# Will this change to a Trainium2 kernel pass its check?

The kernel runs 3 model parts in a row (bitnet, griffin, tinyllama) on the 8 cores of one Trainium2 chip. It is written with Tile and Bass and kept as a source tree under src/, which a build step joins into one file. The check builds it, runs it in the instruction-level simulator with the race detector on, and compares the outputs with a reference. The source before the change passes.

## The change

~~~diff
--- a/src/bitnet/down.py
+++ b/src/bitnet/down.py
@@ -1,29 +1,34 @@
-from src.bitnet.blocks import halves, hid_landing, mine, parts, size, tail_landing
+from src.bitnet.blocks import hid_landing, mine, parts, size, tail_landing
 from src.bitnet.config import FF_BLOCKS, TOKENS
 from src.common.dims import ALU, CORES, P
 from src.common.matmul import Turns, accumulate
-def group(k, g, ready=lambda: None):
+def pieces(k, g, ready=lambda: None):
     nc, ar, n = k.nc, k.ar, size(g)
     x2, y = parts(ar.sb("b_x2"), g), parts(ar.sb("b_y"), g)
     hid, tail = hid_landing(k, g), tail_landing(k, g)
-    h, ht = ar.sb("b_hidh")[:, :, :, halves(g)], ar.sb("b_hidth")[:, :, halves(g)]
     inner = [slice(i * n, (i + 1) * n) for i in range(FF_BLOCKS)]
-    for i, at in enumerate(inner):
-        nc.vector.tensor_copy(h[:, i], hid[:, :, at][:, :, mine(k, n)])
-    nc.vector.tensor_copy(ht, tail[:, :, mine(k, n)])
-    for j in range(3):
-        if j == 2:
-            pairs = [(ar.sb("b_wdx")[:, r, i, :], h[:, i, r, :]) for i in range(FF_BLOCKS) for r in range(CORES)]
-            pairs += [(ar.sb("b_wdtx")[:, r, :], ht[:, r, :]) for r in range(CORES)]
-        else:
-            cols = slice(j * P, j * P + P)
-            pairs = [(ar.sb("b_wd")[:, r, i, cols], hid[:, r, at]) for i, at in enumerate(inner) for r in range(CORES)]
-            pairs += [(ar.sb("b_wdt")[:, r, cols], tail[:, r, :]) for r in range(CORES)]
+    def halved():
+        h, ht = ar.sb(f"b_hidh{g}"), ar.sb(f"b_hidth{g}")
+        for i, at in enumerate(inner):
+            nc.vector.tensor_copy(h[:, i], hid[:, :, at][:, :, mine(k, n)])
+        nc.vector.tensor_copy(ht[:], tail[:, :, mine(k, n)])
+        out = [(ar.sb("b_wdx")[:, r, i, :], h[:, i, r, :]) for i in range(FF_BLOCKS) for r in range(CORES)]
+        return out + [(ar.sb("b_wdtx")[:, r, :], ht[:, r, :]) for r in range(CORES)]
+    def full(j):
+        cols = slice(j * P, j * P + P)
+        out = [(ar.sb("b_wd")[:, r, i, cols], hid[:, r, at]) for i, at in enumerate(inner) for r in range(CORES)]
+        return out + [(ar.sb("b_wdt")[:, r, cols], tail[:, r, :]) for r in range(CORES)]
+    def block(j):
+        pairs = halved() if j == 2 else full(j)
         ps = ar.bank("b_down", j, (P, n if j < 2 else n // 2), k.f32)
         accumulate(nc, ps[:], pairs)
         nc.vector.tensor_tensor(y[j], ps[:], x2[j], ALU.add)
         if j == 1:
             ready()
+    return [lambda j=j: block(j) for j in range(3)]
+def group(k, g, ready=lambda: None):
+    for piece in pieces(k, g, ready):
+        piece()
 def rows(k):
     ar = k.ar
     turns = Turns(k.nc, ar, "b_rows")
--- a/src/bitnet/plan.py
+++ b/src/bitnet/plan.py
@@ -1,7 +1,7 @@
 from src.bitnet.config import CHUNKS, D, FF_BLOCKS, FF_OWN, FF_TAIL, HALF_T, KV_OWN, OWN, PIECES, RUN, T, TOKENS
 from src.common.arena import Item
 from src.common.dims import BF, CORES, F32, P
-from src.common.stages import B_ATTN, B_DOWN, B_IN, B_KV, B_OUT, B_Q, B_UP, G_OUT, LOAD, T_OUT
+from src.common.stages import B_ATTN, B_DOWN, B_IN, B_KV, B_OUT, B_Q, B_UP, G_GATE, G_OUT, LOAD, T_OUT
 ITEMS = [
     *(Item(f"b_x{b}_{i}", (m, s.stop - s.start), BF, LOAD, B_IN) for b, (_, m) in enumerate(TOKENS) for i, s in enumerate(PIECES)),
     Item("b_junk", (P, 3, D), BF, B_IN, B_IN),
@@ -26,14 +26,14 @@
     Item("b_wqx", (P, CHUNKS, P), BF, LOAD, B_ATTN),
     Item("b_wo", (P, CHUNKS, 256), BF, LOAD, B_OUT),
     Item("b_wox", (P, CHUNKS, P), BF, LOAD, B_OUT),
-    Item("b_wgu0", (P, 8, 2 * FF_OWN), BF, LOAD, B_UP),
-    Item("b_wgu1", (P, 8, 2 * FF_OWN), BF, LOAD, B_UP),
-    Item("b_wgu2", (P, 4, 2 * FF_OWN), BF, LOAD, B_UP),
-    Item("b_wgut", (P, CHUNKS, P), BF, B_ATTN, B_UP),
-    Item("b_wd", (P, CORES, FF_BLOCKS, 256), BF, B_Q, B_DOWN),
-    Item("b_wdx", (P, CORES, FF_BLOCKS, P), BF, B_OUT, B_DOWN),
-    Item("b_wdt", (FF_TAIL, CORES, 256), BF, B_Q, B_DOWN),
-    Item("b_wdtx", (FF_TAIL, CORES, P), BF, B_OUT, B_DOWN),
+    Item("b_wgu0", (P, 8, 2 * FF_OWN), BF, LOAD, G_GATE),
+    Item("b_wgu1", (P, 8, 2 * FF_OWN), BF, LOAD, G_GATE),
+    Item("b_wgu2", (P, 4, 2 * FF_OWN), BF, LOAD, G_GATE),
+    Item("b_wgut", (P, CHUNKS, P), BF, B_ATTN, G_GATE),
+    Item("b_wd", (P, CORES, FF_BLOCKS, 256), BF, B_Q, G_OUT),
+    Item("b_wdx", (P, CORES, FF_BLOCKS, P), BF, B_OUT, G_OUT),
+    Item("b_wdt", (FF_TAIL, CORES, 256), BF, B_Q, G_OUT),
+    Item("b_wdtx", (FF_TAIL, CORES, P), BF, B_OUT, G_OUT),
     Item("b_krot", (P, 3, 2, P), BF, B_Q, B_Q),
     Item("b_ktmp", (P, 3, 4, 2, 64), BF, B_Q, B_Q),
     Item("b_kT", (P, 2, T), BF, B_Q, B_ATTN),
@@ -46,16 +46,16 @@
     Item("b_soft", (P, 4), F32, B_ATTN, B_ATTN, 6),
     Item("b_mix", (P, OWN), BF, B_ATTN, B_OUT),
     Item("b_mixh", (P, CHUNKS, HALF_T), BF, B_OUT, B_OUT),
-    Item("b_hidh", (P, FF_BLOCKS, CORES, HALF_T), BF, B_UP, B_DOWN),
-    Item("b_hidth", (FF_TAIL, CORES, HALF_T), BF, B_UP, B_DOWN),
-    Item("b_x2", (P, OWN), F32, B_OUT, B_DOWN),
+    *(Item(f"b_hidh{g}", (P, FF_BLOCKS, CORES, n // 2), BF, B_DOWN, G_OUT if g == 2 else B_DOWN) for g, (_, n) in enumerate(TOKENS)),
+    *(Item(f"b_hidth{g}", (FF_TAIL, CORES, n // 2), BF, B_DOWN, G_OUT if g == 2 else B_DOWN) for g, (_, n) in enumerate(TOKENS)),
+    Item("b_x2", (P, OWN), F32, B_OUT, G_OUT),
     Item("b_x2g", (P, OWN), BF, B_OUT, B_UP),
     Item("b_sq", (P, OWN), BF, B_OUT, B_UP),
     Item("b_part", (1, T), F32, B_OUT, B_UP),
-    *(Item(f"b_rstd2_{g}", (P, n), F32, B_UP, B_UP) for g, (_, n) in enumerate(TOKENS)),
-    Item("b_act", (P, 3, P), F32, B_UP, B_UP, 3),
-    *(Item(f"b_hid{g}", (P, FF_BLOCKS * n), BF, B_UP, B_DOWN) for g, (_, n) in enumerate(TOKENS)),
-    *(Item(f"b_hidt{g}", (FF_TAIL, n), BF, B_UP, B_DOWN) for g, (_, n) in enumerate(TOKENS)),
+    *(Item(f"b_rstd2_{g}", (P, n), F32, B_UP, G_GATE if g == 2 else B_UP) for g, (_, n) in enumerate(TOKENS)),
+    Item("b_act", (P, 3, P), F32, B_UP, G_GATE, 3),
+    *(Item(f"b_hid{g}", (P, FF_BLOCKS * n), BF, B_UP, G_OUT if g == 2 else B_DOWN) for g, (_, n) in enumerate(TOKENS)),
+    *(Item(f"b_hidt{g}", (FF_TAIL, n), BF, B_UP, G_OUT if g == 2 else B_DOWN) for g, (_, n) in enumerate(TOKENS)),
     Item("b_y", (P, OWN), BF, B_UP, G_OUT),
     Item("b_yrow", (P, 3, 256), BF, B_DOWN, T_OUT),
     Item("b_yrowx", (64, 3, P), BF, B_DOWN, T_OUT),
--- a/src/bitnet/up.py
+++ b/src/bitnet/up.py
@@ -20,28 +20,33 @@
     for i in range(2):
         src = k.ar.sb(f"b_wgu{part}")[:, :, i * FF_OWN + FF_BLOCKS * P : (i + 1) * FF_OWN]
         k.nc.vector.tensor_copy(k.ar.sb("b_wgut")[:, chunks, 64 * i : 64 * i + FF_TAIL], src)
-def group(k, g, between=lambda: None):
-    nc, ar, n, held = k.nc, k.ar, size(g), None
+def pieces(k, g, between=lambda: None):
+    nc, ar, n, held = k.nc, k.ar, size(g), {}
     acts = moving(x2_landing(k, g), g)
-    for j in range(FF_BLOCKS):
-        ps = [ar.bank("b_up", 2 * (FF_BLOCKS * g + j) + i, (P, n), k.f32) for i in range(2)]
+    def block(j):
+        ps = held[j] = [ar.bank("b_up", 2 * (FF_BLOCKS * g + j) + i, (P, n), k.f32) for i in range(2)]
         for i in range(2):
             accumulate(nc, ps[i][:], [(weight(k, c, i * FF_OWN + j * P), a) for c, a in acts])
             if (j, i) == (0, 0):
                 between()
         if j == 0:
             rstd_sum(k, g)
-            held = ps
-            continue
+            return
         if j == 1:
             rstd_spread(k, g)
-            leave(k, g, 0, held)
+            leave(k, g, 0, held[0])
         leave(k, g, j, ps)
-    k.marks[f"hid_{g}"] = k.ex.gather(hid_landing(k, g), ar.sb(f"b_hid{g}")[:])
-    ps, tail = ar.bank("b_tail", 0, (P, n), k.f32), ar.sb(f"b_hidt{g}")
-    accumulate(nc, ps[:], [(ar.sb("b_wgut")[:, c, :], a) for c, a in acts])
-    square_relu(k, g, tail, tail[:], ps, ps, FF_TAIL, 64)
-    k.ex.gather(tail_landing(k, g), tail[:])
+        if j == FF_BLOCKS - 1:
+            k.marks[f"hid_{g}"] = k.ex.gather(hid_landing(k, g), ar.sb(f"b_hid{g}")[:])
+    def tail():
+        ps, out = ar.bank("b_tail", 0, (P, n), k.f32), ar.sb(f"b_hidt{g}")
+        accumulate(nc, ps[:], [(ar.sb("b_wgut")[:, c, :], a) for c, a in acts])
+        square_relu(k, g, out, out[:], ps, ps, FF_TAIL, 64)
+        k.ex.gather(tail_landing(k, g), out[:])
+    return [lambda j=j: block(j) for j in range(FF_BLOCKS)] + [tail]
+def group(k, g, between=lambda: None):
+    for piece in pieces(k, g, between):
+        piece()
 def leave(k, g, j, ps):
     hid = k.ar.sb(f"b_hid{g}")
     square_relu(k, g, hid, hid[:, j * size(g) : (j + 1) * size(g)], ps[0], ps[1], P)
--- a/src/griffin/down.py
+++ b/src/griffin/down.py
@@ -3,7 +3,7 @@
 from src.griffin.config import FF_BLOCKS, OWN_H, T, TH, slot, tokens
 from src.griffin.up import hidden
 def landing(k, h):
-    return k.ex.view("ex_a", OWN_H, 4096 + h * CORES * OWN_H)
+    return k.ex.view("ex_a", OWN_H, h * CORES * OWN_H)
 def project(k, h):
     nc, ar = k.nc, k.ar
     hid, mine = ar.sb(f"g_hid{h}"), ar.sb(f"g_part{h}")
--- a/src/griffin/gates.py
+++ b/src/griffin/gates.py
@@ -1,6 +1,8 @@
-from src.common.dims import ACT, ALU
-from src.griffin.config import OWN, TH, slot, tokens
-from src.griffin.proj import landed, sums
+from src.common.dims import ACT, ALU, CORES
+from src.griffin.config import OWN_H, TH, slot, tokens
+from src.griffin.proj import landed, sums, u_landing
+def landing(k, h):
+    return k.ex.view("ex_a", OWN_H, h * CORES * OWN_H)
 def run(k, h):
     ar, got = k.ar, {}
     tiles = [ar.next("g_gate") for _ in range(2)]
@@ -9,7 +11,7 @@
         if i % 2:
             gates(k, h, i // 2, tiles[i // 2], got[i - 1], ps)
     blocks = [(ar.sb(w), j) for j in range(2) for w in ("g_wr", "g_wi")]
-    sums(k, f"g_gates{h}", blocks, landed(k.ex.view("ex_b", OWN, 4096), h), leave)
+    sums(k, f"g_gates{h}", blocks, landed(u_landing(k, h)), leave)
     for j in range(2):
         k.nc.scalar.activation(tiles[j][:, 3, :], tiles[j][:, 3, :], ACT.Sqrt, bias=1.0)
         scan(k, h, j, tiles[j])
@@ -34,5 +36,5 @@
     mine = ar.sb("g_mix")[:, slot(h)]
     nc.vector.tensor_tensor(mine[:, j * TH : (j + 1) * TH], trail[:, tokens(h)], ar.sb("g_side")[:, j, tokens(h)], ALU.mult)
     if j == 1:
-        k.marks[f"g_{h}"] = k.ex.gather(k.ex.view("ex_a", OWN)[:, :, slot(h)], mine)
+        k.marks[f"g_{h}"] = k.ex.gather(landing(k, h), mine)
 
--- a/src/griffin/out.py
+++ b/src/griffin/out.py
@@ -1,7 +1,8 @@
 from src.bitnet.blocks import parts
 from src.common import norms
 from src.common.dims import ACT, ALU
-from src.griffin.config import D, EPS, OWN, TH, slot, tokens
+from src.griffin import enter, gates
+from src.griffin.config import D, EPS, TH, slot, tokens
 from src.griffin.proj import landed, sums
 def run(k, h):
     nc, ar = k.nc, k.ar
@@ -13,10 +14,10 @@
         nc.vector.scalar_tensor_tensor(x2, ps[:], k.cols.col("g_b_o", j), y[j], ALU.add, ALU.add)
         nc.vector.tensor_scalar(mine[:, at], x2, k.cols.col("g_g_m", j), None, ALU.mult)
         if j == 1:
-            k.marks[f"x2b_{h}"] = k.ex.gather(k.ex.view("ex_b", OWN)[:, :, slot(h)], mine)
+            k.marks[f"x2b_{h}"] = k.ex.gather(enter.landing(k, h), mine)
         nc.scalar.activation(sq[j], x2, ACT.Square)
     blocks = [(ar.sb("g_wo"), j) for j in range(2)]
-    sums(k, f"g_out{h}", blocks, landed(k.ex.view("ex_a", OWN), h), leave)
+    sums(k, f"g_out{h}", blocks, landed(gates.landing(k, h)), leave)
     part = ar.sb("g_part")[:, tokens(h)]
     norms.partial_sums(nc, ar, part, sq, "g_stat")
     k.ex.stack(ar.sb("ex_p0")[:, tokens(h)], part)
--- a/src/griffin/plan.py
+++ b/src/griffin/plan.py
@@ -8,22 +8,22 @@
     Item("g_wr", (P, CHUNKS, 256), BF, B_UP, G_GATE),
     Item("g_wi", (P, CHUNKS, 256), BF, B_UP, G_GATE),
     Item("g_wo", (P, CHUNKS, 256), BF, B_UP, G_OUT),
-    Item("g_wg", (P, CHUNKS, FF_OWN), BF, B_DOWN, G_UP),
+    Item("g_wg", (P, CHUNKS, FF_OWN), BF, G_OUT, G_UP),
     Item("g_wm", (P, CHUNKS, FF_OWN), BF, B_DOWN, G_UP),
-    Item("g_wd", (P, FF_BLOCKS, D), BF, B_DOWN, G_DOWN),
+    Item("g_wd", (P, FF_BLOCKS, D), BF, G_OUT, G_DOWN),
     Item("g_col", (P, 32), F32, B_UP, G_DOWN),
     Item("g_xg", (P, OWN), BF, B_UP, G_PROJ),
     Item("g_sq", (P, OWN), BF, B_UP, G_OUT),
     Item("g_part", (1, 2 * T), F32, B_UP, G_UP),
-    Item("g_rstd", (P, T), F32, B_DOWN, G_PROJ),
+    Item("g_rstd", (P, T), F32, G_PROJ, G_PROJ),
     Item("g_rstd0", (P, TH), F32, G_UP, G_UP),
     Item("g_rstd1", (P, TH), F32, G_UP, G_UP),
     Item("g_diag", (P, TAPS, 2, P), BF, B_UP, G_PROJ),
     Item("g_pad", (P, 2, T + TAPS - 1), BF, B_UP, G_PROJ),
-    Item("g_tmp", (P, TH), F32, B_DOWN, G_UP, 8),
-    Item("g_side", (P, 2, T), F32, B_DOWN, G_GATE),
-    Item("g_u", (P, 2, T), F32, B_DOWN, G_GATE),
-    Item("g_ub", (P, OWN), BF, B_DOWN, G_GATE),
+    Item("g_tmp", (P, TH), F32, G_PROJ, G_UP, 8),
+    Item("g_side", (P, 2, T), F32, G_PROJ, G_GATE),
+    Item("g_u", (P, 2, T), F32, G_PROJ, G_GATE),
+    Item("g_ub", (P, OWN), BF, G_PROJ, G_GATE),
     Item("g_gate", (P, 6, TH), F32, G_GATE, G_GATE, 4),
     Item("g_trail", (P, 2, T), F32, G_GATE, G_GATE),
     Item("g_mix", (P, OWN), BF, G_GATE, G_OUT),
--- a/src/griffin/proj.py
+++ b/src/griffin/proj.py
@@ -1,9 +1,11 @@
-from src.common.dims import ACT, ALU, P
+from src.common.dims import ACT, ALU, CORES, P
 from src.common.matmul import Sum
-from src.griffin.config import CHUNKS, OWN, TAPS, TH, slot, tokens
+from src.griffin.config import CHUNKS, OWN_H, TAPS, TH, slot, tokens
 from src.griffin.enter import landing, rstd_spread, rstd_sum
-def landed(every, h):
-    return [every[:, c // 2, slot(h)][:, (c % 2) * TH : (c % 2 + 1) * TH] for c in range(CHUNKS)]
+def landed(every):
+    return [every[:, c // 2, (c % 2) * TH : (c % 2 + 1) * TH] for c in range(CHUNKS)]
+def u_landing(k, h):
+    return k.ex.view("ex_b", OWN_H, (2 + h) * CORES * OWN_H)
 def block(w, j, acts):
     return [(w[:, c, j * P : j * P + P], a) for c, a in enumerate(acts)]
 def sums(k, banks, blocks, acts, leave, first=0):
@@ -12,10 +14,9 @@
         Sum(k.nc, ps[:], len(acts)).add(block(w, j, acts))
         leave(i, ps)
 def run(k, h):
-    ar, every, ps = k.ar, landing(k, h), []
-    acts = [every[:, c // 2, (c % 2) * TH : (c % 2 + 1) * TH] for c in range(CHUNKS)]
+    ar, ps = k.ar, []
     steps = [lambda: None, lambda: rstd_sum(k, h), lambda: rstd_spread(k, h), lambda: None]
-    sums(k, f"g_proj{h}", [(ar.sb(w), j) for w in ("g_wu", "g_wy") for j in range(2)], acts, lambda i, p: (ps.append(p), steps[i]()))
+    sums(k, f"g_proj{h}", [(ar.sb(w), j) for w in ("g_wu", "g_wy") for j in range(2)], landed(landing(k, h)), lambda i, p: (ps.append(p), steps[i]()))
     for j in range(2):
         u(k, h, j, ps[j])
     for j in range(2):
@@ -42,7 +43,7 @@
         pad = ar.sb("g_pad")[:, j, :]
         Sum(nc, ps[:, j, :], TAPS).add([(ar.sb("g_diag")[:, i, j, :], pad[:, h * TH + i : h * TH + i + TH]) for i in range(TAPS)])
     nc.scalar.copy(mine, ps[:].rearrange("p j t -> p (j t)"))
-    k.marks[f"u_{h}"] = k.ex.gather(k.ex.view("ex_b", OWN, 4096)[:, :, slot(h)], mine)
+    k.marks[f"u_{h}"] = k.ex.gather(u_landing(k, h), mine)
     nc.vector.tensor_copy(ar.sb("g_u")[:, :, at], ps[:])
 def zero_pad(k):
     k.nc.gpsimd.memset(k.ar.sb("g_pad")[:, :, : TAPS - 1], 0.0)
--- a/src/griffin/up.py
+++ b/src/griffin/up.py
@@ -1,12 +1,13 @@
 from src.common.dims import ACT, ALU
-from src.griffin.config import FF_BLOCKS, OWN, TH
+from src.griffin import enter
+from src.griffin.config import FF_BLOCKS, TH
 from src.griffin.out import rstd_spread, rstd_sum
 from src.griffin.proj import landed, sums
 def hidden(j):
     return slice(j * TH, (j + 1) * TH)
 def run(k, h):
     ar, held = k.ar, []
-    acts = landed(k.ex.view("ex_b", OWN), h)
+    acts = landed(enter.landing(k, h))
     for j in range(FF_BLOCKS):
         sums(k, f"g_up{h}", [(ar.sb(w), j) for w in ("g_wg", "g_wm")], acts, lambda i, ps: held.append(ps), 2 * j)
         if j == 0:
--- a/src/schedule.py
+++ b/src/schedule.py
@@ -1,6 +1,7 @@
 from src.bitnet import attend, down, load, norm_in, out, qkv, up
 from src.common import consts
 from src.common.dims import ACT
+from src.common.weave import Weave
 from src.griffin import down as g_down
 from src.griffin import enter, gates, proj, rates
 from src.griffin import load as g_load
@@ -76,22 +77,28 @@
     tables_of_all(k)
     k.stream.run("g_wu", "g_wy", "g_wr", "g_wi", "g_wo")
     up.group(k, 1)
-    up.group(k, 2)
-    k.stream.run("g_wm", "g_wg")
+    weave = Weave()
+    weave.add(up.pieces(k, 2))
+    k.stream.run("g_wm")
     for h in range(2):
         down.group(k, h, lambda: enter.ready(k, h))
         enter.squares(k, h)
+        weave.fill(h == 0)
     k.nc.scalar.preload_act_table(ACT.Gelu_apprx_tanh)
-def griffin(k):
+    return weave
+def griffin(k, weave):
     proj.run(k, 0)
-    down.group(k, 2)
+    weave.fill(2)
     proj.run(k, 1)
     k.nc.scalar.preload_act_table(ACT.Exp)
-    for h in range(2):
-        gates.run(k, h)
-    k.stream.run("g_wd", after="g_1")
+    gates.run(k, 0)
+    weave.fill(1)
+    gates.run(k, 1)
+    k.stream.run("g_wg", "g_wd", after="g_1")
+    weave.add(down.pieces(k, 2))
     for h in range(2):
         g_out.run(k, h)
+        weave.fill(2)
     k.stream.run("t_k", "t_wk1", "t_wv", "t_wq", "t_v", after="x2b_1")
     down.rows(k)
     for h in range(2):
@@ -120,7 +127,6 @@
     t_out.finish(k)
 def run(k):
     with k.tc.manual_schedule():
-        bitnet(k)
-        griffin(k)
+        griffin(k, bitnet(k))
         tinyllama(k)
 
~~~

## Review

The diff moves the up and down pieces of group 2 through a Weave and calls fill on it from src/schedule.py. In which order do the streams and stages stand in src/schedule.py today?

~~~text
$ cat -n src/schedule.py | sed -n '1,80p'
1	from src.bitnet import attend, down, load, norm_in, out, qkv, up
2	from src.common import consts
3	from src.common.dims import ACT
4	from src.griffin import down as g_down
5	from src.griffin import enter, gates, proj, rates
6	from src.griffin import load as g_load
7	from src.griffin import out as g_out
8	from src.griffin import up as g_up
9	from src.tinyllama import attend as t_attend
10	from src.tinyllama import cache, tables
11	from src.tinyllama import enter as t_enter
12	from src.tinyllama import load as t_load
13	from src.tinyllama import out as t_out
14	from src.tinyllama import qkv as t_qkv
15	def start(k):
16	    nc, stream = k.nc, k.stream
17	    load.gains_in(k)
18	    nc.scalar.preload_act_table(ACT.Exp)
19	    k.read_index(nc.vector)
20	    consts.make(nc, k.ar)
21	    load.clear(k)
22	    stream.run(*(f"b_x{b}_{i}" for i in range(2) for b in range(3)), "b_wkv", "b_rope")
23	    k.read_index(nc.sync, nc.gpsimd)
24	    consts.warm(nc, k.ar, "warm7", 9)
25	    norm_in.gains(k)
26	    consts.warm(nc, k.ar, "warm7", 5)
27	    stream.fine = True
28	    stream.run("b_wqx", "b_wq", "b_wo", "b_wox", "b_xown", "b_xownb", "b_xext")
29	    load.gains(k)
30	    stream.run("b_wgu0", "b_wgu1", "b_wgu2")
31	    later_columns(k)
32	    attend.masks(k)
33	def later_columns(k):
34	    g_load.columns(k)
35	    t_load.columns(k)
36	    k.cols.load("rows", "rows")
37	def tables_of_all(k):
38	    rates.columns(k)
39	    proj.zero_pad(k)
40	    proj.tap_matrices(k)
41	    tables.rotation(k)
42	    tables.masks(k)
43	    tables.zero_queries(k)
44	def first_projections(k):
45	    for g in range(3):
46	        qkv.kv(k, g)
47	    k.read_index(k.nc.scalar)
48	    norm_in.turn_rope(k)
49	    norm_in.rope_tables(k)
50	    heads = [qkv.queries(k, j) for j in (2, 0, 1)]
51	    for i, (sums, products, _) in enumerate(heads):
52	        sums()
53	        products()
54	        if i:
55	            heads[i - 1][2]()
56	        qkv.pick(k, i)
57	    for g in range(2):
58	        qkv.turn_keys(k, g)
59	    heads[2][2]()
60	def bitnet(k):
61	    start(k)
62	    norm_in.stats(k)
63	    norm_in.turn_x(k)
64	    norm_in.rstd(k)
65	    first_projections(k)
66	    attend.run(k, {1: lambda: None, 2: lambda: qkv.turn_keys(k, 2)})
67	    norm_in.residual(k)
68	    k.cols.turn("rows1", "b_s")
69	    k.nc.gpsimd.memset(k.ar.sb("b_wgut")[:], 0.0)
70	    out.run(k)
71	    k.stream.run("b_wd", "b_wdt", "b_wdx", "b_wdtx", after="x2_1")
72	    for part in range(3):
73	        up.pack_tails(k, part)
74	    up.group(k, 0, lambda: out.squares(k, 2))
75	    k.cols.turn("rows", "b_s")
76	    tables_of_all(k)
77	    k.stream.run("g_wu", "g_wy", "g_wr", "g_wi", "g_wo")
78	    up.group(k, 1)
79	    up.group(k, 2)
80	    k.stream.run("g_wm", "g_wg")
~~~

The diff imports Weave from src.common.weave and moves views of ex_a and ex_b. Where in src/ do Weave, ex.view and the ex_a and ex_b tiles stand, and which calls gather or stack into them?

~~~text
$ grep -rnE 'Weave|ex\.view|"ex_[a-z0-9]+|\.gather\(|\.stack\(|_landing|landing\(' src
src/griffin/gates.py:12:    sums(k, f"g_gates{h}", blocks, landed(k.ex.view("ex_b", OWN, 4096), h), leave)
src/griffin/gates.py:37:        k.marks[f"g_{h}"] = k.ex.gather(k.ex.view("ex_a", OWN)[:, :, slot(h)], mine)
src/griffin/down.py:5:def landing(k, h):
src/griffin/down.py:6:    return k.ex.view("ex_a", OWN_H, 4096 + h * CORES * OWN_H)
src/griffin/down.py:16:    k.marks[f"y1_{h}"] = k.ex.scatter(landing(k, h), mine[:])
src/griffin/down.py:19:    got = landing(k, h)
src/griffin/proj.py:15:    ar, every, ps = k.ar, landing(k, h), []
src/griffin/proj.py:45:    k.marks[f"u_{h}"] = k.ex.gather(k.ex.view("ex_b", OWN, 4096)[:, :, slot(h)], mine)
src/griffin/enter.py:5:def landing(k, h):
src/griffin/enter.py:6:    return k.ex.view("ex_b", OWN_H, h * CORES * OWN_H)
src/griffin/enter.py:12:    k.marks[f"y0_{h}"] = k.ex.gather(landing(k, h), mine)
src/griffin/enter.py:18:    k.ex.stack(ar.sb("ex_p1")[:, tokens(h)], part)
src/griffin/enter.py:21:    norms.rstd_sum(k.nc, k.ar, [k.ar.sb("ex_p1")[:, tokens(h)]], k.ar.sb("g_col")[:, at : at + 1], TH, D, EPS, "g_stat")
src/griffin/up.py:9:    acts = landed(k.ex.view("ex_b", OWN), h)
src/griffin/out.py:16:            k.marks[f"x2b_{h}"] = k.ex.gather(k.ex.view("ex_b", OWN)[:, :, slot(h)], mine)
src/griffin/out.py:19:    sums(k, f"g_out{h}", blocks, landed(k.ex.view("ex_a", OWN), h), leave)
src/griffin/out.py:22:    k.ex.stack(ar.sb("ex_p0")[:, tokens(h)], part)
src/griffin/out.py:25:    norms.rstd_sum(k.nc, k.ar, [k.ar.sb("ex_p0")[:, tokens(h)]], k.ar.sb("g_col")[:, at : at + 1], TH, D, EPS, "g_stat")
src/common/weave.py:1:class Weave:
src/common/exchange.py:5:BUFFERS = {"ex_a": (P, 9216, BF), "ex_b": (P, 9216, BF), "ex_t": (48, 2560, BF), "ex_p0": (CORES, 320, F32), "ex_p1": (CORES, 512, F32)}
src/tinyllama/enter.py:12:        k.marks["y1"] = k.ex.gather(k.ex.view("ex_b", 2 * B), ar.sb("t_xg")[:].rearrange("p j b -> p (j b)"))
src/tinyllama/enter.py:15:        k.ex.stack(ar.sb("ex_p1")[:, :B], ar.sb("t_part")[:])
src/tinyllama/enter.py:19:    every = k.ex.view("ex_b", 2 * B).rearrange("p r (j b) -> p (r j) b", j=2)
src/tinyllama/enter.py:21:    nc.vector.tensor_copy(ar.sb("t_mine")[:], ar.sb("ex_p1")[:, at])
src/tinyllama/out.py:7:    k.ex.gather(k.ex.view("ex_b", 4 * NB, MIX_AT), k.ar.sb("t_mixT")[:].rearrange("p m b -> p (m b)"))
src/tinyllama/out.py:10:    mix = k.ex.view("ex_b", 4 * NB, MIX_AT)
src/tinyllama/out.py:18:    k.ex.gather(k.ex.view("ex_b", 2 * B, OUT_AT), y[:].rearrange("p j b -> p (j b)"))
src/tinyllama/out.py:21:    got = k.ex.view("ex_b", 2 * B, OUT_AT)
src/bitnet/down.py:1:from src.bitnet.blocks import halves, hid_landing, mine, parts, size, tail_landing
src/bitnet/down.py:8:    hid, tail = hid_landing(k, g), tail_landing(k, g)
src/bitnet/up.py:1:from src.bitnet.blocks import hid_landing, moving, size, tail_landing, x2_landing
src/bitnet/up.py:25:    acts = moving(x2_landing(k, g), g)
src/bitnet/up.py:40:    k.marks[f"hid_{g}"] = k.ex.gather(hid_landing(k, g), ar.sb(f"b_hid{g}")[:])
src/bitnet/up.py:44:    k.ex.gather(tail_landing(k, g), tail[:])
src/bitnet/attend.py:2:from src.bitnet.blocks import halves, mix_landing, parts, span, whole
src/bitnet/attend.py:72:            k.marks["mix"] = k.ex.gather(mix_landing(k, g), whole(k, "b_mix", g))
src/bitnet/qkv.py:2:from src.bitnet.blocks import halves, kv_landing, mine, size, span
src/bitnet/qkv.py:11:    k.marks["kv"] = k.ex.gather(kv_landing(k, g), own.rearrange("p s n -> p (s n)"))
src/bitnet/qkv.py:16:    copy(every.rearrange("p s (r n) -> p s r n", r=8), kv_landing(k, g).rearrange("p r (s n) -> p s r n", s=2))
src/bitnet/blocks.py:21:def kv_landing(k, g):
(55 lines in all)
~~~

The grep answered: the buffers are set in src/common/exchange.py with ex_a and ex_b of 9216 columns each, and src/bitnet/blocks.py sets the BitNet landings. src/schedule.py line 79 runs up group 2 before line 80 streams. At which columns and in which buffer do x2, hid and tail of each group land?

~~~text
$ cat -n src/bitnet/blocks.py | sed -n '1,60p'
1	from concourse import bass
2	from src.bitnet.config import FF_BLOCKS, FF_TAIL, KV_OWN, TOKENS
3	from src.common.dims import CORES
4	def size(g):
5	    return TOKENS[g][1]
6	def span(g):
7	    a, n = TOKENS[g]
8	    return slice(a, a + n)
9	def halves(g):
10	    a, n = TOKENS[g]
11	    return slice(a // 2, (a + n) // 2)
12	def part(g):
13	    a, n = TOKENS[g]
14	    return slice(5 * a // 2, 5 * (a + n) // 2)
15	def inner(n):
16	    return slice(0, n), slice(n, 2 * n), slice(2 * n, 5 * n // 2)
17	def whole(k, name, g):
18	    return k.ar.sb(name)[:, part(g)]
19	def parts(own, g):
20	    return [own[:, part(g)][:, s] for s in inner(size(g))]
21	def kv_landing(k, g):
22	    name, at = (("ex_a", 7680), ("ex_b", 6400), ("ex_b", 7680))[g]
23	    return k.ex.view(name, 2 * KV_OWN, at, rows=size(g))
24	def mix_landing(k, g):
25	    return k.ex.view("ex_a", 5 * size(g) // 2, 3 * CORES * TOKENS[g][0])
26	def x2_landing(k, g):
27	    return k.ex.view("ex_b", 5 * size(g) // 2, CORES * part(g).start) if g < 2 else k.ex.view("ex_a", 5 * size(g) // 2, 7680)
28	def hid_landing(k, g):
29	    return k.ex.view("ex_a", FF_BLOCKS * size(g), FF_BLOCKS * CORES * TOKENS[g][0])
30	def tail_landing(k, g):
31	    return k.ex.view("ex_t", size(g), CORES * TOKENS[g][0], rows=FF_TAIL)
32	def moving(every, g):
33	    s = inner(size(g))
34	    full = [(2 * r + j, every[:, r, s[j]]) for j in range(2) for r in range(CORES)]
35	    return full + [(16 + q, every[:, q::4, s[2]]) for q in range(4)]
36	def mine(k, n, engine=None):
37	    return bass.ds(k.core(engine or k.nc.vector).half * (n // 2), n // 2)
38	def half_moving(k, every, g, t):
39	    n, copy = size(g), k.nc.vector.tensor_copy
40	    s = inner(n)
41	    for j in range(2):
42	        copy(t[:, j:16:2, :], every[:, :, s[j]][:, :, mine(k, n)])
43	    extra = every.rearrange("p (h q) f -> p h q f", h=2)[:, bass.ds(k.core(k.nc.vector).half, 1), :, s[2]]
44	    copy(t[:, 16:, :], extra.squeeze(1))
45	    return [(c, t[:, c, :]) for cs in (range(0, 16, 2), range(1, 16, 2), range(16, 20)) for c in cs]
~~~

The grep pointed to src/common/exchange.py line 5 for the buffers. How do view, gather, scatter and stack there count arrivals, and does any of them wait until the readers of the old content on other cores are done?

~~~text
$ cat -n src/common/exchange.py | sed -n '1,80p'
1	from src.common.arena import Item
2	from src.common.dims import BF, CORES, F32, GROUPS, P
3	from src.common.stages import LAST, LOAD
4	SENDS = 40
5	BUFFERS = {"ex_a": (P, 9216, BF), "ex_b": (P, 9216, BF), "ex_t": (48, 2560, BF), "ex_p0": (CORES, 320, F32), "ex_p1": (CORES, 512, F32)}
6	ITEMS = [Item(n, (p, c), t, LOAD, LAST) for n, (p, c, t) in BUFFERS.items()]
7	class Exchange:
8	    def __init__(self, tc, stack, arena):
9	        self.tc, self.scope, self.ar = tc, stack, arena
10	        self.bufs = [arena.sb(n)[:] for n in BUFFERS]
11	    def claim(self, buf):
12	        self.bufs.append(buf)
13	    def open(self):
14	        self.cc = self.scope.enter_context(self.tc.collective(replica_groups=GROUPS, shared_outs=self.bufs, sems=SENDS))
15	        self.free = list(self.cc.sems)
16	    def view(self, name, width, at=0, rows=None):
17	        buf = self.ar.sb(name)
18	        n = buf.shape[0] if rows is None else rows
19	        return buf[:n, at : at + CORES * width].rearrange("p (r f) -> p r f", r=CORES)
20	    def _send(self, every, mine, **pattern):
21	        sem = self.free.pop(0)
22	        inc = self.cc.remote_dma_broadcast_einops(every, mine, remote_sem=sem, **pattern)
23	        sent = self.cc.last_trigger
24	        self.cc.wait_inc(sem, inc, acquire=[every])
25	        return sent
26	    def gather(self, every, mine):
27	        return self._send(every, mine, repeat="R p f -> S p R f")
28	    def scatter(self, every, mine):
29	        return self._send(every, mine, rearrange="R p S f -> S p R f")
30	    def stack(self, every, mine):
31	        return self._send(every, mine, repeat="R p f -> S (R p) f")
~~~

The first read ended at src/schedule.py line 80, inside bitnet. Which stages and streams follow there, and which marks do the streams wait for?

~~~text
$ cat -n src/schedule.py | sed -n '80,130p'
80	    k.stream.run("g_wm", "g_wg")
81	    for h in range(2):
82	        down.group(k, h, lambda: enter.ready(k, h))
83	        enter.squares(k, h)
84	    k.nc.scalar.preload_act_table(ACT.Gelu_apprx_tanh)
85	def griffin(k):
86	    proj.run(k, 0)
87	    down.group(k, 2)
88	    proj.run(k, 1)
89	    k.nc.scalar.preload_act_table(ACT.Exp)
90	    for h in range(2):
91	        gates.run(k, h)
92	    k.stream.run("g_wd", after="g_1")
93	    for h in range(2):
94	        g_out.run(k, h)
95	    k.stream.run("t_k", "t_wk1", "t_wv", "t_wq", "t_v", after="x2b_1")
96	    down.rows(k)
97	    for h in range(2):
98	        g_up.run(k, h)
99	        if h == 1:
100	            down.send(k)
101	        g_down.project(k, h)
102	    t_load.double_keys(k)
103	    g_down.collect(k, 0, lambda k, j: None)
104	    g_down.rows(k, 0)
105	    cache.turn_keys(k, range(6))
106	    g_down.collect(k, 1, t_enter.ready)
107	    cache.turn_keys(k, range(6, 12))
108	    k.stream.run("t_wo", after="y1")
109	    k.sinks[0].store(k.outs[0])
110	    k.nc.scalar.preload_act_table(ACT.Exp)
111	def tinyllama(k):
112	    t_enter.mine(k)
113	    t_qkv.run(k)
114	    g_down.rows(k, 1)
115	    g_down.send(k)
116	    k.sinks[1].store(k.outs[1])
117	    t_attend.run(k)
118	    t_out.send_mix(k)
119	    t_out.project(k)
120	    t_out.finish(k)
121	def run(k):
122	    with k.tc.manual_schedule():
123	        bitnet(k)
124	        griffin(k)
125	        tinyllama(k)
~~~

The same grep showed the class Weave in src/common/weave.py line 1, whose fill decides how many pieces run at each point. What do all lines of that file say, so that the order of the pieces can be written out?

~~~text
$ grep -rnE . src/common/weave.py
1:class Weave:
2:    def __init__(self):
3:        self.todo = []
4:    def add(self, pieces):
5:        self.todo += pieces
6:    def fill(self, n=1):
7:        for piece in self.todo[:n]:
8:            piece()
9:        self.todo = self.todo[n:]
10:    def rest(self):
11:        self.fill(len(self.todo))
12:def in_steps(steps, n):
13:    for t in range(n + len(steps) - 1):
14:        for s, step in enumerate(steps):
15:            if 0 <= t - s < n:
16:                step(t - s)
~~~

src/common/weave.py line 7 cuts the list: the fills run 1, 2 and 1 up pieces, then 2 and 1 of the three down pieces. The exchange has no wait for remote readers. How does src/common/arena.py, which src/bitnet/plan.py imports Item from, place and hand out slots and banks across stages?

~~~text
$ cat -n src/common/arena.py | sed -n '1,80p'
1	from dataclasses import dataclass
2	from src.common.dims import row_bytes
3	SBUF_BYTES = 206 * 1024
4	BANK_BYTES = 2048
5	BANKS = 8
6	ALIGN = 64
7	@dataclass(frozen=True)
8	class Item:
9	    name: str
10	    shape: tuple
11	    dtype: object
12	    first: int
13	    last: int
14	    copies: int = 1
15	    def one(self):
16	        return -(-row_bytes(self.shape, self.dtype) // ALIGN) * ALIGN
17	    def bytes(self):
18	        return self.one() * self.copies
19	def pack(items):
20	    placed, offsets = [], {}
21	    for it in sorted(items, key=lambda i: (-i.bytes(), i.first, i.name)):
22	        live = sorted((o, o + n) for o, n, a, b in placed if a <= it.last and it.first <= b)
23	        at = 0
24	        for lo, hi in live:
25	            if lo - at >= it.bytes():
26	                break
27	            at = max(at, hi)
28	        assert at + it.bytes() <= SBUF_BYTES, f"arena: no room for {it.name} at {at}, {it.bytes()} bytes"
29	        assert it.name not in offsets, f"arena: {it.name} is listed twice"
30	        offsets[it.name] = at
31	        placed.append((at, it.bytes(), it.first, it.last))
32	    return offsets
33	class Arena:
34	    def __init__(self, tc, stack, items, banks):
35	        self.items = {it.name: it for it in items}
36	        self.offsets = pack(items)
37	        self.pool = stack.enter_context(tc.sbuf_pool(name="arena", bufs=1))
38	        self.banks = stack.enter_context(tc.psum_pool(name="banks", bufs=1))
39	        self.plan = banks
40	        self.tiles, self.turn, self.made = {}, {}, 0
41	    def _tile(self, it, copy):
42	        self.made += 1
43	        tag = f"{it.name}_{self.made}"
44	        return self.pool.tile(list(it.shape), it.dtype, name=tag, tag=tag, offset=self.offsets[it.name] + copy * it.one())
45	    def sb(self, name):
46	        if name not in self.tiles:
47	            self.tiles[name] = self._tile(self.items[name], 0)
48	        return self.tiles[name]
49	    def next(self, name):
50	        it = self.items[name]
51	        n = self.turn.get(name, 0)
52	        self.turn[name] = n + 1
53	        return self._tile(it, n % it.copies)
54	    def bank(self, name, i, shape, dtype):
55	        k = self.plan[name][i % len(self.plan[name])]
56	        assert k * BANK_BYTES + row_bytes(shape, dtype) <= BANKS * BANK_BYTES, shape
57	        self.made += 1
58	        tag = f"bank{k}_{self.made}"
59	        return self.banks.tile(list(shape), dtype, name=tag, tag=tag, offset=k * BANK_BYTES)
~~~

Open hazards: PSUM banks of b_up, b_tail and b_down held past their stage, memory placed by shortened stage ranges, remote overwrites in ex_a and ex_b, and engine order. Which bank lines and token sizes does src/ declare, and where are the ranges of stages numbered?

~~~text
$ grep -rnE 'Bank|BANKS|banks|^(FF_BLOCKS|TOKENS|T|TH|OWN|OWN_H|HALF_T|PIECES|MIX_AT|OUT_AT|B|NB)\b.*=|B_DOWN, .*=|= range|range\([0-9]+\)$' src
src/main.py:3:from src.bitnet.plan import BANKS as b_banks
src/main.py:6:from src.common.consts import BANKS as WARM
src/main.py:12:from src.griffin.plan import BANKS as g_banks
src/main.py:16:from src.tinyllama.plan import BANKS as t_banks
src/main.py:33:        arena = Arena(tc, stack, consts.items(LAST) + EXCHANGE + BITNET + GRIFFIN + TINYLLAMA, {**WARM, **b_banks, **g_banks, **t_banks})
src/griffin/proj.py:9:def sums(k, banks, blocks, acts, leave, first=0):
src/griffin/proj.py:11:        ps = k.ar.bank(banks, first + i, (P, TH), k.f32)
src/griffin/config.py:1:T, D = 256, 2048
src/griffin/config.py:4:OWN = 2 * T
src/griffin/config.py:5:OWN_H = 2 * TH
src/griffin/config.py:10:FF_BLOCKS = FF_OWN // 128
src/griffin/plan.py:39:BANKS = {
src/common/stages.py:1:LOAD, B_IN, B_KV, B_Q, B_ATTN, B_OUT, B_UP, B_DOWN, G_PROJ, G_GATE, G_OUT, G_UP, G_DOWN, T_QKV, T_ATTN, T_OUT = range(16)
src/common/arena.py:5:BANKS = 8
src/common/arena.py:34:    def __init__(self, tc, stack, items, banks):
src/common/arena.py:38:        self.banks = stack.enter_context(tc.psum_pool(name="banks", bufs=1))
src/common/arena.py:39:        self.plan = banks
src/common/arena.py:56:        assert k * BANK_BYTES + row_bytes(shape, dtype) <= BANKS * BANK_BYTES, shape
src/common/arena.py:59:        return self.banks.tile(list(shape), dtype, name=tag, tag=tag, offset=k * BANK_BYTES)
src/common/consts.py:5:BANKS = {"warm0": (0,), "warm4": (4,), "warm7": (7,)}
src/common/matmul.py:14:    def __init__(self, nc, ar, banks, first=0):
src/common/matmul.py:15:        self.nc, self.ar, self.banks, self.n = nc, ar, banks, first - 1
src/common/matmul.py:18:        return self.ar.bank(self.banks, self.n, shape, BF)
src/tinyllama/config.py:1:B, D = 48, 2048
src/tinyllama/config.py:3:NB = B // 2
src/tinyllama/plan.py:41:BANKS = {
src/tinyllama/out.py:5:MIX_AT, OUT_AT = 5120, 6144
src/bitnet/config.py:1:T, D = 320, 2560
src/bitnet/config.py:4:PIECES = (slice(0, 1024), slice(1024, D))
src/bitnet/config.py:6:TOKENS = ((0, 128), (128, 128), (256, 64))
src/bitnet/config.py:7:HALF_T = T // 2
src/bitnet/config.py:10:OWN = 2 * T + HALF_T
src/bitnet/config.py:14:FF_BLOCKS = FF_OWN // 128
src/bitnet/plan.py:63:BANKS = {
~~~

Arena.bank at src/common/arena.py line 54 makes a new tile at a fixed bank offset each time, and sb keeps one tile per name. The grep pointed to src/griffin/plan.py line 39 for BANKS. Which banks do the g_proj, g_gates, g_out and g_stat names take?

~~~text
$ cat -n src/griffin/plan.py | sed -n '1,60p'
1	from src.common.arena import Item
2	from src.common.dims import BF, CORES, F32, P
3	from src.common.stages import B_DOWN, B_UP, G_DOWN, G_GATE, G_OUT, G_PROJ, G_UP, T_OUT
4	from src.griffin.config import CHUNKS, D, FF_BLOCKS, FF_OWN, OWN, OWN_H, T, TAPS, TH
5	ITEMS = [
6	    Item("g_wu", (P, CHUNKS, 256), BF, B_UP, G_PROJ),
7	    Item("g_wy", (P, CHUNKS, 256), BF, B_UP, G_PROJ),
8	    Item("g_wr", (P, CHUNKS, 256), BF, B_UP, G_GATE),
9	    Item("g_wi", (P, CHUNKS, 256), BF, B_UP, G_GATE),
10	    Item("g_wo", (P, CHUNKS, 256), BF, B_UP, G_OUT),
11	    Item("g_wg", (P, CHUNKS, FF_OWN), BF, B_DOWN, G_UP),
12	    Item("g_wm", (P, CHUNKS, FF_OWN), BF, B_DOWN, G_UP),
13	    Item("g_wd", (P, FF_BLOCKS, D), BF, B_DOWN, G_DOWN),
14	    Item("g_col", (P, 32), F32, B_UP, G_DOWN),
15	    Item("g_xg", (P, OWN), BF, B_UP, G_PROJ),
16	    Item("g_sq", (P, OWN), BF, B_UP, G_OUT),
17	    Item("g_part", (1, 2 * T), F32, B_UP, G_UP),
18	    Item("g_rstd", (P, T), F32, B_DOWN, G_PROJ),
19	    Item("g_rstd0", (P, TH), F32, G_UP, G_UP),
20	    Item("g_rstd1", (P, TH), F32, G_UP, G_UP),
21	    Item("g_diag", (P, TAPS, 2, P), BF, B_UP, G_PROJ),
22	    Item("g_pad", (P, 2, T + TAPS - 1), BF, B_UP, G_PROJ),
23	    Item("g_tmp", (P, TH), F32, B_DOWN, G_UP, 8),
24	    Item("g_side", (P, 2, T), F32, B_DOWN, G_GATE),
25	    Item("g_u", (P, 2, T), F32, B_DOWN, G_GATE),
26	    Item("g_ub", (P, OWN), BF, B_DOWN, G_GATE),
27	    Item("g_gate", (P, 6, TH), F32, G_GATE, G_GATE, 4),
28	    Item("g_trail", (P, 2, T), F32, G_GATE, G_GATE),
29	    Item("g_mix", (P, OWN), BF, G_GATE, G_OUT),
30	    Item("g_x2", (P, OWN), F32, G_OUT, G_DOWN),
31	    Item("g_x2g", (P, OWN), BF, G_OUT, G_UP),
32	    Item("g_part0", (P, CORES, OWN_H), BF, G_UP, G_DOWN),
33	    Item("g_part1", (P, CORES, OWN_H), BF, G_UP, G_DOWN),
34	    Item("g_hid0", (P, FF_BLOCKS * TH), BF, G_UP, G_DOWN),
35	    Item("g_hid1", (P, FF_BLOCKS * TH), BF, G_UP, G_DOWN),
36	    Item("g_y", (P, OWN), BF, G_DOWN, T_OUT),
37	    Item("g_yrow", (P, 2, 256), BF, G_DOWN, T_OUT),
38	]
39	BANKS = {
40	    "g_stat": (5,), "g_conv": (5, 1), "g_proj0": (0, 1, 2, 3), "g_proj1": (4, 6, 7, 0),
41	    "g_gates0": (0, 1, 6, 7), "g_gates1": (2, 3, 4, 0), "g_out0": (1, 6), "g_out1": (2, 3),
42	    "g_up0": (0, 1, 2, 3), "g_up1": (4, 6, 7, 0), "g_down0": (1, 2), "g_down1": (3, 5), "g_sum": (0, 4, 6, 7), "g_rows": (4,),
43	}
~~~

The bank grep pointed to src/bitnet/plan.py line 63 for BANKS, which the diff leaves alone. Which banks do b_up, b_tail, b_down and the statistics take, now that their tiles are made between Griffin tiles?

~~~text
$ cat -n src/bitnet/plan.py | sed -n '1,80p'
1	from src.bitnet.config import CHUNKS, D, FF_BLOCKS, FF_OWN, FF_TAIL, HALF_T, KV_OWN, OWN, PIECES, RUN, T, TOKENS
2	from src.common.arena import Item
3	from src.common.dims import BF, CORES, F32, P
4	from src.common.stages import B_ATTN, B_DOWN, B_IN, B_KV, B_OUT, B_Q, B_UP, G_OUT, LOAD, T_OUT
5	ITEMS = [
6	    *(Item(f"b_x{b}_{i}", (m, s.stop - s.start), BF, LOAD, B_IN) for b, (_, m) in enumerate(TOKENS) for i, s in enumerate(PIECES)),
7	    Item("b_junk", (P, 3, D), BF, B_IN, B_IN),
8	    Item("b_wkv", (P, 2, CHUNKS, KV_OWN), BF, LOAD, B_KV),
9	    Item("b_ga", (CHUNKS // RUN, RUN * P), BF, LOAD, B_IN),
10	    Item("b_ga32", (P, CHUNKS), F32, LOAD, B_IN),
11	    Item("b_kvrow", (P, 3, 2, KV_OWN), BF, B_KV, B_Q),
12	    Item("b_kvall", (P, 3, 2, 640), BF, B_Q, B_Q),
13	    Item("b_kv", (P, 3, 2, 2, P), BF, B_Q, B_ATTN),
14	    Item("b_xown", (P, 2, 256), BF, LOAD, B_ATTN),
15	    Item("b_xownb", (64, 256), BF, LOAD, B_ATTN),
16	    Item("b_xext", (64, 3, P), BF, LOAD, B_ATTN),
17	    Item("b_xT", (P, CHUNKS, T), BF, B_IN, B_ATTN),
18	    Item("b_xres", (P, OWN), F32, B_IN, B_OUT),
19	    Item("b_stat", (P, 16), F32, LOAD, B_DOWN),
20	    Item("b_rope", (P, 2, 3, 64), BF, LOAD, B_Q),
21	    Item("b_rstd", (P, T), F32, B_IN, B_Q),
22	    Item("b_cosq", (P, T), F32, B_IN, B_ATTN),
23	    Item("b_sinq", (P, T), F32, B_IN, B_ATTN),
24	    Item("b_turn", (P, T), BF, B_Q, B_ATTN, 6),
25	    Item("b_wq", (P, CHUNKS, 256), BF, LOAD, B_Q),
26	    Item("b_wqx", (P, CHUNKS, P), BF, LOAD, B_ATTN),
27	    Item("b_wo", (P, CHUNKS, 256), BF, LOAD, B_OUT),
28	    Item("b_wox", (P, CHUNKS, P), BF, LOAD, B_OUT),
29	    Item("b_wgu0", (P, 8, 2 * FF_OWN), BF, LOAD, B_UP),
30	    Item("b_wgu1", (P, 8, 2 * FF_OWN), BF, LOAD, B_UP),
31	    Item("b_wgu2", (P, 4, 2 * FF_OWN), BF, LOAD, B_UP),
32	    Item("b_wgut", (P, CHUNKS, P), BF, B_ATTN, B_UP),
33	    Item("b_wd", (P, CORES, FF_BLOCKS, 256), BF, B_Q, B_DOWN),
34	    Item("b_wdx", (P, CORES, FF_BLOCKS, P), BF, B_OUT, B_DOWN),
35	    Item("b_wdt", (FF_TAIL, CORES, 256), BF, B_Q, B_DOWN),
36	    Item("b_wdtx", (FF_TAIL, CORES, P), BF, B_OUT, B_DOWN),
37	    Item("b_krot", (P, 3, 2, P), BF, B_Q, B_Q),
38	    Item("b_ktmp", (P, 3, 4, 2, 64), BF, B_Q, B_Q),
39	    Item("b_kT", (P, 2, T), BF, B_Q, B_ATTN),
40	    Item("b_qT", (P, 2, T), BF, B_Q, B_ATTN),
41	    Item("b_qx", (P, HALF_T), BF, B_Q, B_ATTN),
42	    Item("b_masks", (64, 2, 192), BF, LOAD, B_IN),
43	    Item("b_maskx", (64, 192), BF, LOAD, B_ATTN),
44	    Item("b_p", (P, T), BF, B_ATTN, B_ATTN, 6),
45	    Item("b_pT", (P, 3, P), BF, B_ATTN, B_ATTN, 3),
46	    Item("b_soft", (P, 4), F32, B_ATTN, B_ATTN, 6),
47	    Item("b_mix", (P, OWN), BF, B_ATTN, B_OUT),
48	    Item("b_mixh", (P, CHUNKS, HALF_T), BF, B_OUT, B_OUT),
49	    Item("b_hidh", (P, FF_BLOCKS, CORES, HALF_T), BF, B_UP, B_DOWN),
50	    Item("b_hidth", (FF_TAIL, CORES, HALF_T), BF, B_UP, B_DOWN),
51	    Item("b_x2", (P, OWN), F32, B_OUT, B_DOWN),
52	    Item("b_x2g", (P, OWN), BF, B_OUT, B_UP),
53	    Item("b_sq", (P, OWN), BF, B_OUT, B_UP),
54	    Item("b_part", (1, T), F32, B_OUT, B_UP),
55	    *(Item(f"b_rstd2_{g}", (P, n), F32, B_UP, B_UP) for g, (_, n) in enumerate(TOKENS)),
56	    Item("b_act", (P, 3, P), F32, B_UP, B_UP, 3),
57	    *(Item(f"b_hid{g}", (P, FF_BLOCKS * n), BF, B_UP, B_DOWN) for g, (_, n) in enumerate(TOKENS)),
58	    *(Item(f"b_hidt{g}", (FF_TAIL, n), BF, B_UP, B_DOWN) for g, (_, n) in enumerate(TOKENS)),
59	    Item("b_y", (P, OWN), BF, B_UP, G_OUT),
60	    Item("b_yrow", (P, 3, 256), BF, B_DOWN, T_OUT),
61	    Item("b_yrowx", (64, 3, P), BF, B_DOWN, T_OUT),
62	]
63	BANKS = {
64	    "b_x": (0, 1, 2, 3), "b_stat": (4,), "b_tables": (5, 6), "b_kv": (7, 0, 1), "b_q": (2, 3, 7),
65	    "b_s": (0, 1), "b_turn": (2, 3), "b_mix": (4,),
66	    "b_out": (6, 7, 5), "b_up": (0, 1, 2, 3, 6, 7), "b_tail": (5,), "b_down": (6, 7, 4), "b_rows": (4, 5),
67	}
~~~

The exchange grep pointed to src/griffin/proj.py, where sums makes a bank tile per block at line 11 and the diff reshapes run. How long does proj.run hold its g_proj tiles, and which other bank and SBUF tiles does it make meanwhile?

~~~text
$ cat -n src/griffin/proj.py | sed -n '1,60p'
1	from src.common.dims import ACT, ALU, P
2	from src.common.matmul import Sum
3	from src.griffin.config import CHUNKS, OWN, TAPS, TH, slot, tokens
4	from src.griffin.enter import landing, rstd_spread, rstd_sum
5	def landed(every, h):
6	    return [every[:, c // 2, slot(h)][:, (c % 2) * TH : (c % 2 + 1) * TH] for c in range(CHUNKS)]
7	def block(w, j, acts):
8	    return [(w[:, c, j * P : j * P + P], a) for c, a in enumerate(acts)]
9	def sums(k, banks, blocks, acts, leave, first=0):
10	    for i, (w, j) in enumerate(blocks):
11	        ps = k.ar.bank(banks, first + i, (P, TH), k.f32)
12	        Sum(k.nc, ps[:], len(acts)).add(block(w, j, acts))
13	        leave(i, ps)
14	def run(k, h):
15	    ar, every, ps = k.ar, landing(k, h), []
16	    acts = [every[:, c // 2, (c % 2) * TH : (c % 2 + 1) * TH] for c in range(CHUNKS)]
17	    steps = [lambda: None, lambda: rstd_sum(k, h), lambda: rstd_spread(k, h), lambda: None]
18	    sums(k, f"g_proj{h}", [(ar.sb(w), j) for w in ("g_wu", "g_wy") for j in range(2)], acts, lambda i, p: (ps.append(p), steps[i]()))
19	    for j in range(2):
20	        u(k, h, j, ps[j])
21	    for j in range(2):
22	        side(k, h, j, ps[2 + j])
23	    convolve(k, h)
24	def scaled(k, h, ps):
25	    t = k.ar.next("g_tmp")
26	    k.nc.vector.tensor_tensor(t[:], ps[:], k.ar.sb("g_rstd")[:, tokens(h)], ALU.mult)
27	    return t
28	def u(k, h, j, ps):
29	    t = scaled(k, h, ps)
30	    pad = k.ar.sb("g_pad")[:, j, TAPS - 1 :]
31	    k.nc.scalar.activation(pad[:, tokens(h)], t[:], ACT.Identity, bias=k.cols.col("g_b_u", j))
32	def tap_matrices(k):
33	    for i in range(TAPS):
34	        for j in range(2):
35	            tap = k.cols.col("g_taps", 2 * i + j)
36	            k.nc.vector.tensor_scalar(k.ar.sb("g_diag")[:, i, j, :], k.ar.sb("ident")[:], tap, None, ALU.mult)
37	def convolve(k, h):
38	    nc, ar, at = k.nc, k.ar, tokens(h)
39	    ps = ar.bank("g_conv", h, (P, 2, TH), k.f32)
40	    mine = ar.sb("g_ub")[:, slot(h)]
41	    for j in range(2):
42	        pad = ar.sb("g_pad")[:, j, :]
43	        Sum(nc, ps[:, j, :], TAPS).add([(ar.sb("g_diag")[:, i, j, :], pad[:, h * TH + i : h * TH + i + TH]) for i in range(TAPS)])
44	    nc.scalar.copy(mine, ps[:].rearrange("p j t -> p (j t)"))
45	    k.marks[f"u_{h}"] = k.ex.gather(k.ex.view("ex_b", OWN, 4096)[:, :, slot(h)], mine)
46	    nc.vector.tensor_copy(ar.sb("g_u")[:, :, at], ps[:])
47	def zero_pad(k):
48	    k.nc.gpsimd.memset(k.ar.sb("g_pad")[:, :, : TAPS - 1], 0.0)
49	def side(k, h, j, ps):
50	    t = scaled(k, h, ps)
51	    out = k.ar.sb("g_side")[:, j, tokens(h)]
52	    k.nc.scalar.activation(out, t[:], ACT.Gelu_apprx_tanh, bias=k.cols.col("g_b_y", j))
~~~

The diff splits src/bitnet/up.py group into pieces with the first pair of b_up tiles kept in held across proj.run. Which tiles does square_relu write and read there?

~~~text
$ cat -n src/bitnet/up.py | sed -n '1,80p'
1	from src.bitnet.blocks import hid_landing, moving, size, tail_landing, x2_landing
2	from src.bitnet.out import rstd_spread, rstd_sum
3	from src.bitnet.config import CHUNKS, FF_BLOCKS, FF_OWN, FF_TAIL
4	from src.common.dims import ACT, ALU, P
5	from src.common.matmul import accumulate
6	def square_relu(k, g, tile, out, gate, up, rows, at=0):
7	    t, rstd = k.ar.next("b_act"), k.ar.sb(f"b_rstd2_{g}")
8	    a, b, c = (t[:rows, i, : size(g)] for i in range(3))
9	    def body(op):
10	        first = op("dve", lambda e: e.scalar_tensor_tensor(a, gate[:rows], 0.0, rstd[:rows], ALU.max, ALU.mult))
11	        other = op("dve", lambda e: e.tensor_tensor(b, up[at : at + rows], rstd[at : at + rows], ALU.mult))
12	        squared = op("act", lambda e: e.activation(c, a, ACT.Square), first)
13	        op("pool", lambda e: e.tensor_tensor(out, c, b, ALU.mult), other, squared)
14	    k.chain.run([t, rstd, tile, gate] + [up] * (up is not gate), body)
15	def weight(k, c, at):
16	    t = k.ar.sb(f"b_wgu{c % 2}")[:, c // 2] if c < 16 else k.ar.sb("b_wgu2")[:, c - 16]
17	    return t[:, at : at + P]
18	def pack_tails(k, part):
19	    chunks = (slice(0, 16, 2), slice(1, 16, 2), slice(16, 20))[part]
20	    for i in range(2):
21	        src = k.ar.sb(f"b_wgu{part}")[:, :, i * FF_OWN + FF_BLOCKS * P : (i + 1) * FF_OWN]
22	        k.nc.vector.tensor_copy(k.ar.sb("b_wgut")[:, chunks, 64 * i : 64 * i + FF_TAIL], src)
23	def group(k, g, between=lambda: None):
24	    nc, ar, n, held = k.nc, k.ar, size(g), None
25	    acts = moving(x2_landing(k, g), g)
26	    for j in range(FF_BLOCKS):
27	        ps = [ar.bank("b_up", 2 * (FF_BLOCKS * g + j) + i, (P, n), k.f32) for i in range(2)]
28	        for i in range(2):
29	            accumulate(nc, ps[i][:], [(weight(k, c, i * FF_OWN + j * P), a) for c, a in acts])
30	            if (j, i) == (0, 0):
31	                between()
32	        if j == 0:
33	            rstd_sum(k, g)
34	            held = ps
35	            continue
36	        if j == 1:
37	            rstd_spread(k, g)
38	            leave(k, g, 0, held)
39	        leave(k, g, j, ps)
40	    k.marks[f"hid_{g}"] = k.ex.gather(hid_landing(k, g), ar.sb(f"b_hid{g}")[:])
41	    ps, tail = ar.bank("b_tail", 0, (P, n), k.f32), ar.sb(f"b_hidt{g}")
42	    accumulate(nc, ps[:], [(ar.sb("b_wgut")[:, c, :], a) for c, a in acts])
43	    square_relu(k, g, tail, tail[:], ps, ps, FF_TAIL, 64)
44	    k.ex.gather(tail_landing(k, g), tail[:])
45	def leave(k, g, j, ps):
46	    hid = k.ar.sb(f"b_hid{g}")
47	    square_relu(k, g, hid, hid[:, j * size(g) : (j + 1) * size(g)], ps[0], ps[1], P)
~~~

The four reads answered the bank question: b_up for group 2, block 0 takes banks 0 and 1, and g_proj0 takes banks 0, 1, 2 and 3. With held[0] read only after proj.run(k, 0), the two live ranges cross. How the library treats that crossing was not read, so the kind of failure is likely, not shown. What does the check report?

## Verdict

1. The change runs up block 0 of group 2 after down.group 0: Weave.fill(h == 0) takes one piece for h = 0 and none for h = 1. Blocks 1 and 2 follow after proj.run(k, 0).
2. Block 0 makes b_up tiles at indices 2 * (3 * 2 + 0) + 0 and + 1, that is 12 and 13 (FF_BLOCKS = 3 is likely, its number was not printed). Modulo the six entries these are banks 0 and 1. They stay in held[0] until block 1 runs leave.
3. Before, up.group(k, 2) read them before any Griffin bank was made.
4. Now proj.run(k, 0) makes g_proj0 tiles in banks 0, 1, 2, 3 (src/griffin/plan.py line 40) while held[0] is unread. Arena.bank only places a new tile at the same offset.
5. The matrix product into bank 0 must likely wait for the release of the held tile, whose reader is the vector operation in square_relu. That operation stands behind scaled, a vector read of the g_proj0 tiles. Each waits for the other, so a deadlock is likely; a bad read is the alternative, since the library's release rule was not read.
6. Remote overwrites: g_mix and y1 landings take columns 0 to 4096 of ex_a, and hid_2 starts at 3 * 8 * 256 = 6144, so these are apart. The u landings end at 8192 of 9216. The SBUF packing and the queues stay open, but weigh less than the bank crossing.

Forecast: deadlock.

## The check

~~~text
tile_stack_bitnet_griffin_tinyllama.py: 45 modules, 1719 lines
E   concourse.bass_interp.DeadlockException: Deadlock detected!
E   Tile bank0_238_2102 (needed by I-2103, InstMatmult from src/common/matmul.py:7) is waiting for a slot of tag 'bank0_238' (without tag= or offset=, a tile's tag is its name) of pool 'banks' (bufs=1); live tiles on the bytes of that tag's free slots: bank0_229_1936.
E   If tiles on the same bytes must be live at the same time, give one of them other bytes, for example with offset= or a larger ring window.
Core 0 deadlocked waiting for tile slot bank0_238_2102 (space=PSUM, bytes=262144, tag=Some("bank0_238_banks_98")) in I-2103
(cores stuck: [0]; every core's waits and its program are in check.log)
1 failed
~~~

## Finding the cause

The check confirmed the crossing: bank0_238 cannot be placed while bank0_229 is live. One cure is to find banks free during proj.run(k, 0), and statistics may be held across it too. What do the lines of src/common/norms.py make, and from which bank name, in the sum and the spread?

~~~text
$ grep -rnE . src/common/norms.py
1:from src.common.dims import ALU, CORES, F32, P, blocks
2:def rsqrt_mean(nc, ar, out, sums, n, width, eps):
3:    full, rest = n // P, n % P
4:    for rows, at in ((P, slice(0, full)), (rest, slice(full, full + 1))):
5:        if rows and at.stop > at.start:
6:            nc.vector.tensor_scalar(out[:rows, at], sums[:rows, at], 1.0 / width, eps, ALU.mult, ALU.add)
7:            nc.gpsimd.tensor_tensor(out[:rows, at], out[:rows, at], ar.sb("expo")[:rows, at], ALU.pow)
8:def columns_to_rows(nc, ar, ps, cols, n):
9:    for b, (a, m) in enumerate(blocks(n)):
10:        one = cols[:m, b : b + 1].broadcast_to([m, P])
11:        nc.tensor.matmul(ps[:, a : a + m], one, ar.sb("ident32")[:m, :m], start=True, stop=True)
12:def sum_cores(nc, ar, ps, parts, n):
13:    for b, (a, m) in enumerate(blocks(n)):
14:        for i, part in enumerate(parts):
15:            first, last = i == 0, i == len(parts) - 1
16:            nc.tensor.matmul(ps[:m, b : b + 1], part[:, a : a + m], ar.sb("ones32")[:CORES, :1], start=first, stop=last)
17:def partial_sums(nc, ar, out, squares, bank):
18:    ps = ar.bank(bank, 0, tuple(out.shape), F32)
19:    last = len(squares) - 1
20:    for j, sq in enumerate(squares):
21:        nc.tensor.matmul(ps[:], ar.sb("ones")[:, :1], sq, start=j == 0, stop=j == last)
22:    nc.vector.tensor_copy(out, ps[:])
23:def rstd_sum(nc, ar, parts, cols, n, width, eps, bank):
24:    ps = ar.bank(bank, 0, (P, 4), F32)
25:    sum_cores(nc, ar, ps, parts, n)
26:    rsqrt_mean(nc, ar, cols, ps, n, width, eps)
27:def rstd_spread(nc, ar, out, cols, n, bank):
28:    rows = ar.bank(bank, 0, (P, n), F32)
29:    columns_to_rows(nc, ar, rows, cols, n)
30:    nc.scalar.copy(out[:], rows[:])
~~~

The bank line of src/griffin/plan.py gives g_stat bank 5 and g_conv banks 5 and 1, and that of src/bitnet/plan.py gives b_stat bank 4. Which lines in src/ use a bank directly or name a stat, so that every tile live between up block 0 and block 1 can be listed?

~~~text
$ grep -rnE '\.bank\(|_stat"|Turns\(|rstd_sum|rstd_spread' src
src/griffin/down.py:11:        ps = ar.bank(f"g_down{h}", n, (P, 4, TH), k.f32)
src/griffin/down.py:22:        ps = ar.bank("g_sum", 2 * h + j, (P, TH), k.f32)
src/griffin/down.py:29:    ps = Turns(k.nc, ar, "g_rows").bank((P, 2 * P))
src/griffin/proj.py:4:from src.griffin.enter import landing, rstd_spread, rstd_sum
src/griffin/proj.py:13:        ps = k.ar.bank(banks, first + i, (P, TH), k.f32)
src/griffin/proj.py:18:    steps = [lambda: None, lambda: rstd_sum(k, h), lambda: rstd_spread(k, h), lambda: None]
src/griffin/proj.py:40:    ps = ar.bank("g_conv", h, (P, 2, TH), k.f32)
src/griffin/plan.py:40:    "g_stat": (5,), "g_conv": (5, 1), "g_proj0": (0, 1, 2, 3), "g_proj1": (4, 6, 7, 0),
src/griffin/enter.py:17:    norms.partial_sums(k.nc, ar, part, [sq[:, :TH], sq[:, TH:]], "g_stat")
src/griffin/enter.py:19:def rstd_sum(k, h):
src/griffin/enter.py:21:    norms.rstd_sum(k.nc, k.ar, [k.ar.sb("ex_p1")[:, tokens(h)]], k.ar.sb("g_col")[:, at : at + 1], TH, D, EPS, "g_stat")
src/griffin/enter.py:22:def rstd_spread(k, h):
src/griffin/enter.py:24:    norms.rstd_spread(k.nc, k.ar, k.ar.sb("g_rstd")[:, tokens(h)], k.ar.sb("g_col")[:, at : at + 1], TH, "g_stat")
src/griffin/up.py:4:from src.griffin.out import rstd_spread, rstd_sum
src/griffin/up.py:14:            rstd_sum(k, h)
src/griffin/up.py:17:            rstd_spread(k, h)
src/griffin/out.py:22:    norms.partial_sums(nc, ar, part, sq, "g_stat")
src/griffin/out.py:24:def rstd_sum(k, h):
src/griffin/out.py:26:    norms.rstd_sum(k.nc, k.ar, [k.ar.sb("ex_p0")[:, tokens(h)]], k.ar.sb("g_col")[:, at : at + 1], TH, D, EPS, "g_stat")
src/griffin/out.py:27:def rstd_spread(k, h):
src/griffin/out.py:29:    norms.rstd_spread(k.nc, k.ar, k.ar.sb(f"g_rstd{h}"), k.ar.sb("g_col")[:, at : at + 1], TH, "g_stat")
src/common/consts.py:20:    ps = ps or ar.bank(bank, 0, (P, 512), F32)
src/common/consts.py:56:        ps = self.ar.bank(bank, 0, (P, P), BF)
src/common/matmul.py:18:        return self.ar.bank(self.banks, self.n, shape, BF)
src/common/norms.py:18:    ps = ar.bank(bank, 0, tuple(out.shape), F32)
src/common/norms.py:23:def rstd_sum(nc, ar, parts, cols, n, width, eps, bank):
src/common/norms.py:24:    ps = ar.bank(bank, 0, (P, 4), F32)
src/common/norms.py:27:def rstd_spread(nc, ar, out, cols, n, bank):
src/common/norms.py:28:    rows = ar.bank(bank, 0, (P, n), F32)
src/tinyllama/plan.py:23:    Item("t_stat", (P, 8), F32, T_QKV, T_ATTN),
src/tinyllama/plan.py:42:    "t_cache": (4, 5), "t_stat": (4,), "t_qkv": (0, 1, 2, 3), "t_s": (0, 2), "t_turn": (4, 5), "t_mix": (6, 7),
src/tinyllama/enter.py:14:        norms.partial_sums(nc, ar, ar.sb("t_part")[:], sq, "t_stat")
src/tinyllama/enter.py:22:def rstd_sum(k):
src/tinyllama/enter.py:23:    norms.rstd_sum(k.nc, k.ar, [k.ar.sb("t_mine")[:]], k.ar.sb("t_stat")[:, 0:1], NB, D, EPS, "t_stat")
src/tinyllama/enter.py:24:def rstd_spread(k):
src/tinyllama/enter.py:25:    norms.rstd_spread(k.nc, k.ar, k.ar.sb("t_rstd"), k.ar.sb("t_stat")[:, 0:1], NB, "t_stat")
src/tinyllama/cache.py:6:    turns = Turns(k.nc, ar, "t_cache")
src/tinyllama/cache.py:8:        ps = turns.bank((P, S))
src/tinyllama/attend.py:8:    s = ar.bank("t_s", rb, (P, KEYS), k.f32)
src/tinyllama/attend.py:24:    turns = Turns(nc, ar, "t_turn", rb)
(86 lines in all)
~~~

The verdict output gave only the deadlock on bank 0 and named check.log. Which further lines there name bank0_229, bank0_238 or a live tile, and do they name other banks that are stuck as well?

~~~text
$ grep -rnE 'bank[0-9]_[0-9]+|live tiles|waiting for' check.log
2:Core 0, ins I-2104, InstMatmult from src/common/matmul.py:7 deadlocked waiting for instruction I-2103, InstMatmult from src/common/matmul.py:7 to start in instruction I-2104
3:Core 0, ins I-2105, InstMatmult from src/common/matmul.py:7 deadlocked waiting for instruction I-2104, InstMatmult from src/common/matmul.py:7 to start in instruction I-2105
4:Core 0, ins I-2106, InstMatmult from src/common/matmul.py:7 deadlocked waiting for instruction I-2105, InstMatmult from src/common/matmul.py:7 to start in instruction I-2106
5:Core 0, ins I-2107, InstMatmult from src/common/matmul.py:7 deadlocked waiting for instruction I-2106, InstMatmult from src/common/matmul.py:7 to start in instruction I-2107
6:Core 0, ins I-2108, InstMatmult from src/common/matmul.py:7 deadlocked waiting for instruction I-2107, InstMatmult from src/common/matmul.py:7 to start in instruction I-2108
7:Core 0, ins I-2109, InstMatmult from src/common/matmul.py:7 deadlocked waiting for instruction I-2108, InstMatmult from src/common/matmul.py:7 to start in instruction I-2109
8:Core 0, ins I-2110, InstMatmult from src/common/matmul.py:7 deadlocked waiting for instruction I-2109, InstMatmult from src/common/matmul.py:7 to start in instruction I-2110
9:Core 0, ins I-2111, InstMatmult from src/common/matmul.py:7 deadlocked waiting for instruction I-2110, InstMatmult from src/common/matmul.py:7 to start in instruction I-2111
10:Core 0, ins I-2112, InstMatmult from src/common/matmul.py:7 deadlocked waiting for instruction I-2111, InstMatmult from src/common/matmul.py:7 to start in instruction I-2112
11:Core 0, ins I-2113, InstMatmult from src/common/matmul.py:7 deadlocked waiting for instruction I-2112, InstMatmult from src/common/matmul.py:7 to start in instruction I-2113
12:Core 0, ins I-2114, InstMatmult from src/common/matmul.py:7 deadlocked waiting for instruction I-2113, InstMatmult from src/common/matmul.py:7 to start in instruction I-2114
13:Core 0, ins I-2115, InstMatmult from src/common/matmul.py:7 deadlocked waiting for instruction I-2114, InstMatmult from src/common/matmul.py:7 to start in instruction I-2115
14:Core 0, ins I-2116, InstMatmult from src/common/matmul.py:7 deadlocked waiting for instruction I-2115, InstMatmult from src/common/matmul.py:7 to start in instruction I-2116
15:Core 0, ins I-2117, InstMatmult from src/common/matmul.py:7 deadlocked waiting for instruction I-2116, InstMatmult from src/common/matmul.py:7 to start in instruction I-2117
16:Core 0, ins I-2118, InstMatmult from src/common/matmul.py:7 deadlocked waiting for instruction I-2117, InstMatmult from src/common/matmul.py:7 to start in instruction I-2118
17:Core 0, ins I-2120, InstMatmult from src/common/matmul.py:7 deadlocked waiting for instruction I-2118, InstMatmult from src/common/matmul.py:7 to start in instruction I-2120
[cut]
~~~

Each bank tile in src/common/norms.py is made and read within one function, so the pair of held b_up tiles is what crosses proj.run. check.log showed the product chain behind I-2103, the product that the check's message says needs bank0_238. The columns pass from sum to spread in SBUF: which tile holds them in src/bitnet/out.py, which src/bitnet/up.py line 2 imports?

~~~text
$ cat -n src/bitnet/out.py | sed -n '1,70p'
1	from src.bitnet.blocks import halves, half_moving, mine, mix_landing, moving, parts, size, span, whole, x2_landing
2	from src.bitnet.config import D, EPS
3	from src.common import norms
4	from src.common.dims import ACT, ALU, P
5	from src.common.matmul import accumulate
6	def group(k, g, between=lambda: None):
7	    nc, ar, n = k.nc, k.ar, size(g)
8	    x2, x2g, sq, res = (parts(ar.sb(name), g) for name in ("b_x2", "b_x2g", "b_sq", "b_xres"))
9	    every = mix_landing(k, g)
10	    acts, own = moving(every, g), half_moving(k, every, g, ar.sb("b_mixh")[:, :, halves(g)])
11	    for j in range(3):
12	        w = ar.sb("b_wo")[:, :, j * P : j * P + P] if j < 2 else ar.sb("b_wox")
13	        ps = ar.bank("b_out", j, (P, n if j < 2 else n // 2), k.f32)
14	        accumulate(nc, ps[:], [(w[:, c, :], a) for c, a in (acts if j < 2 else own)])
15	        nc.vector.tensor_tensor(x2[j], ps[:], res[j], ALU.add)
16	        nc.vector.tensor_scalar(x2g[j], x2[j], k.cols.col("b_gm", j), None, ALU.mult)
17	        if j == 2:
18	            k.marks[f"x2_{g}"] = k.ex.gather(x2_landing(k, g), whole(k, "b_x2g", g))
19	        nc.scalar.activation(sq[j], x2[j], ACT.Square)
20	        if j == 0:
21	            between()
22	def squares(k, g):
23	    nc, ar, n = k.nc, k.ar, size(g)
24	    sq = parts(ar.sb("b_sq"), g)
25	    ps = ar.bank("b_stat", 0, (1, 3 * n // 2), k.f32)
26	    one, out = ar.sb("ones")[:, :1], ar.sb("b_part")[:, span(g)]
27	    accumulate(nc, ps[:, :n], [(one, sq[j]) for j in range(2)])
28	    accumulate(nc, ps[:, n:], [(one, sq[2])])
29	    nc.vector.tensor_copy(out, ps[:, :n])
30	    half = out[:, mine(k, n)]
31	    nc.vector.tensor_tensor(half, half, ps[:, n:], ALU.add)
32	    k.ex.stack(ar.sb("ex_p0")[:, span(g)], out)
33	def run(k):
34	    group(k, 0)
35	    group(k, 1, lambda: squares(k, 0))
36	    group(k, 2, lambda: squares(k, 1))
37	def rstd_sum(k, g):
38	    ar, at = k.ar, 6 + g
39	    norms.rstd_sum(k.nc, ar, [ar.sb("ex_p0")[:, span(g)]], ar.sb("b_stat")[:, at : at + 1], size(g), D, EPS, "b_stat")
40	def rstd_spread(k, g):
41	    ar, at = k.ar, 6 + g
42	    norms.rstd_spread(k.nc, ar, ar.sb(f"b_rstd2_{g}"), ar.sb("b_stat")[:, at : at + 1], size(g), "b_stat")
~~~

The declarations put b_stat at stages LOAD to B_DOWN, unchanged by the diff, while spread now runs after proj.run(k, 0). Where in src/ is the SBUF tile b_stat, or a griffin tile of a shortened range such as g_tmp, taken?

~~~text
$ grep -rnE 'sb\("b_stat|next\("|"(g_tmp|g_side|g_u|g_ub|g_rstd|b_x2|g_wg|g_wd)"' src
src/griffin/gates.py:8:    tiles = [ar.next("g_gate") for _ in range(2)]
src/griffin/gates.py:28:    nc.vector.scalar_tensor_tensor(iu, ti, 1.0, ar.sb("g_u")[:, j, tokens(h)], ALU.add, ALU.mult)
src/griffin/gates.py:37:    nc.vector.tensor_tensor(mine[:, j * TH : (j + 1) * TH], trail[:, tokens(h)], ar.sb("g_side")[:, j, tokens(h)], ALU.mult)
src/griffin/down.py:14:            Sum(nc, ps[:, i, :], FF_BLOCKS).add([(ar.sb("g_wd")[:, c, at : at + P], hid[:, hidden(c)]) for c in range(FF_BLOCKS)])
src/griffin/proj.py:26:    t = k.ar.next("g_tmp")
src/griffin/proj.py:27:    k.nc.vector.tensor_tensor(t[:], ps[:], k.ar.sb("g_rstd")[:, tokens(h)], ALU.mult)
src/griffin/proj.py:41:    mine = ar.sb("g_ub")[:, slot(h)]
src/griffin/proj.py:47:    nc.vector.tensor_copy(ar.sb("g_u")[:, :, at], ps[:])
src/griffin/proj.py:52:    out = k.ar.sb("g_side")[:, j, tokens(h)]
src/griffin/plan.py:11:    Item("g_wg", (P, CHUNKS, FF_OWN), BF, G_OUT, G_UP),
src/griffin/plan.py:13:    Item("g_wd", (P, FF_BLOCKS, D), BF, G_OUT, G_DOWN),
src/griffin/plan.py:18:    Item("g_rstd", (P, T), F32, G_PROJ, G_PROJ),
src/griffin/plan.py:23:    Item("g_tmp", (P, TH), F32, G_PROJ, G_UP, 8),
src/griffin/plan.py:24:    Item("g_side", (P, 2, T), F32, G_PROJ, G_GATE),
src/griffin/plan.py:25:    Item("g_u", (P, 2, T), F32, G_PROJ, G_GATE),
src/griffin/plan.py:26:    Item("g_ub", (P, OWN), BF, G_PROJ, G_GATE),
src/griffin/enter.py:24:    norms.rstd_spread(k.nc, k.ar, k.ar.sb("g_rstd")[:, tokens(h)], k.ar.sb("g_col")[:, at : at + 1], TH, "g_stat")
src/griffin/up.py:12:        sums(k, f"g_up{h}", [(ar.sb(w), j) for w in ("g_wg", "g_wm")], acts, lambda i, ps: held.append(ps), 2 * j)
src/griffin/up.py:21:    t, rstd, hid = [k.ar.next("g_tmp") for _ in range(2)], k.ar.sb(f"g_rstd{h}"), k.ar.sb(f"g_hid{h}")
src/schedule.py:97:    k.stream.run("g_wg", "g_wd", after="g_1")
src/bitnet/down.py:7:    x2, y = parts(ar.sb("b_x2"), g), parts(ar.sb("b_y"), g)
src/bitnet/norm_in.py:39:    st, junk = k.ar.sb("b_stat"), k.ar.sb("b_junk")
src/bitnet/norm_in.py:45:    st = k.ar.sb("b_stat")
src/bitnet/norm_in.py:52:    columns_to_rows(nc, ar, rows, ar.sb("b_stat")[:, 3:6], T)
src/bitnet/plan.py:51:    Item("b_x2", (P, OWN), F32, B_OUT, G_OUT),
src/bitnet/up.py:7:    t, rstd = k.ar.next("b_act"), k.ar.sb(f"b_rstd2_{g}")
src/bitnet/attend.py:32:        self.st, self.e = ar.next("b_soft"), ar.next("b_p")
src/bitnet/attend.py:37:        p = ar.next("b_p")
src/bitnet/attend.py:40:        self.pT, ps = ar.next("b_pT"), ar.bank("b_turn", self.n, (P, 3, P), BF)
src/bitnet/qkv.py:10:    nc.vector.tensor_scalar(own, ps[:n], ar.sb("b_stat")[:n, 3 + g : 4 + g], None, ALU.mult)
src/bitnet/qkv.py:39:    parts = [ar.next("b_turn") for _ in range(2)]
src/bitnet/out.py:8:    x2, x2g, sq, res = (parts(ar.sb(name), g) for name in ("b_x2", "b_x2g", "b_sq", "b_xres"))
src/bitnet/out.py:39:    norms.rstd_sum(k.nc, ar, [ar.sb("ex_p0")[:, span(g)]], ar.sb("b_stat")[:, at : at + 1], size(g), D, EPS, "b_stat")
src/bitnet/out.py:42:    norms.rstd_spread(k.nc, ar, ar.sb(f"b_rstd2_{g}"), ar.sb("b_stat")[:, at : at + 1], size(g), "b_stat")
~~~

The check printed bank0_229 as the live tile; its full name may be tied to a source line. Which lines in check.log name a slot, a release or bank 1?

~~~text
$ grep -rnE 'tile slot|bank0_229|bank1_230|release' check.log
6545:Core 0, ins I-5138, BassTilePoolBoundary (release boundary of pool banks) from src/main.py:32 deadlocked waiting for instruction I-4295, InstTensorCopy from src/griffin/down.py:15 to complete in instruction I-5138
6546:Core 0, ins I-5138, BassTilePoolBoundary (release boundary of pool banks) from src/main.py:32 deadlocked waiting for instruction I-3087, InstMatmult from src/common/matmul.py:7 to complete in instruction I-5138
6547:Core 0, ins I-5138, BassTilePoolBoundary (release boundary of pool banks) from src/main.py:32 deadlocked waiting for instruction I-2760, InstMatmult from src/common/matmul.py:7 to complete in instruction I-5138
6548:Core 0, ins I-5138, BassTilePoolBoundary (release boundary of pool banks) from src/main.py:32 deadlocked waiting for instruction I-4522, InstMatmult from src/common/matmul.py:21 to complete in instruction I-5138
6549:Core 0, ins I-5138, BassTilePoolBoundary (release boundary of pool banks) from src/main.py:32 deadlocked waiting for instruction I-3314, InstMatmult from src/common/matmul.py:7 to complete in instruction I-5138
6550:Core 0, ins I-5138, BassTilePoolBoundary (release boundary of pool banks) from src/main.py:32 deadlocked waiting for instruction I-2106, InstMatmult from src/common/matmul.py:7 to complete in instruction I-5138
6551:Core 0, ins I-5138, BassTilePoolBoundary (release boundary of pool banks) from src/main.py:32 deadlocked waiting for instruction I-4422, InstMatmult from src/common/matmul.py:21 to complete in instruction I-5138
6552:Core 0, ins I-5138, BassTilePoolBoundary (release boundary of pool banks) from src/main.py:32 deadlocked waiting for instruction I-2333, InstRemoteWaitInc from src/common/pipeline.py:41 to complete in instruction I-5138
6553:Core 0, ins I-5138, BassTilePoolBoundary (release boundary of pool banks) from src/main.py:32 deadlocked waiting for instruction I-4976, InstMatmult from src/tinyllama/attend.py:14 to complete in instruction I-5138
6554:Core 0, ins I-5138, BassTilePoolBoundary (release boundary of pool banks) from src/main.py:32 deadlocked waiting for instruction I-2887, InstMatmult from src/common/matmul.py:7 to complete in instruction I-5138
6555:Core 0, ins I-5138, BassTilePoolBoundary (release boundary of pool banks) from src/main.py:32 deadlocked waiting for instruction I-5530, InstRemoteWaitInc from src/common/pipeline.py:41 to complete in instruction I-5138
6556:Core 0, ins I-5138, BassTilePoolBoundary (release boundary of pool banks) from src/main.py:32 deadlocked waiting for instruction I-4649, InstMatmult from src/common/matmul.py:7 to complete in instruction I-5138
6557:Core 0, ins I-5138, BassTilePoolBoundary (release boundary of pool banks) from src/main.py:32 deadlocked waiting for instruction I-3441, InstRemoteWaitInc from src/common/pipeline.py:41 to complete in instruction I-5138
[cut]
~~~

src/bitnet/out.py answered: lines 39 and 42 pass the columns in SBUF tile b_stat, declared up to B_DOWN, so its bytes beyond that stage remain unproved. The log lines printed showed pool boundaries and nothing on bank 1. This patch moves g_proj0 off banks 0 and 1: does the build then order all slots?

The message names bank0_238, needed by a matrix product, which waits for the bytes of the live tile bank0_229. The change runs up block 0 of group 2 after down.group(k, 0); its b_up tiles take banks 0 and 1 and stay in held[0] of src/bitnet/up.py until block 1 calls leave. src/schedule.py runs block 1 in weave.fill(2), after proj.run(k, 0). That stage makes g_proj0 tiles in banks 0, 1, 2, 3. The first product waits for the release of bank 0, while the reader that frees it follows later in program order, behind the products and reads of proj.run(k, 0). The split across weave.fill(h == 0) and weave.fill(2) set it off, since g_proj0 kept its banks.

~~~diff
--- a/src/griffin/plan.py
+++ b/src/griffin/plan.py
@@ -37,7 +37,7 @@
     Item("g_yrow", (P, 2, 256), BF, G_DOWN, T_OUT),
 ]
 BANKS = {
-    "g_stat": (5,), "g_conv": (5, 1), "g_proj0": (0, 1, 2, 3), "g_proj1": (4, 6, 7, 0),
+    "g_stat": (5,), "g_conv": (5, 1), "g_proj0": (2, 3, 6, 7), "g_proj1": (4, 6, 7, 0),
     "g_gates0": (0, 1, 6, 7), "g_gates1": (2, 3, 4, 0), "g_out0": (1, 6), "g_out1": (2, 3),
     "g_up0": (0, 1, 2, 3), "g_up1": (4, 6, 7, 0), "g_down0": (1, 2), "g_down1": (3, 5), "g_sum": (0, 4, 6, 7), "g_rows": (4,),
 }
~~~

The check likely passes: banks 2, 3, 6 and 7 are free of held tiles during proj.run(k, 0), g_stat and g_conv use bank 5 there, and b_down has released 6 and 7. The b_stat range ending at B_DOWN is the remaining risk, likely a second slot deadlock.

~~~text
tile_stack_bitnet_griffin_tinyllama.py: 45 modules, 1719 lines
Relative error of output 0 in the simulator: 5.371e-03
Relative error of output 1 in the simulator: 6.940e-03
Relative error of output 2 in the simulator: 7.062e-03
1 passed
~~~

## Why

In the changed src/schedule.py, weave.fill(h == 0) makes the b_up pair of up block 0, group 2, in banks 0 and 1. Its readers, in leave, come only in block 1, run by weave.fill(2) after proj.run(k, 0), whose g_proj0 tiles took banks 0 to 3. The build ended in a deadlock of Tile's scheduler: bank0_238, needed by a matrix product, waited while bank0_229 was live on its bytes. With g_proj0 on banks 2, 3, 6 and 7 and nothing else altered, the check passed. The runs do not isolate bank 1, since the patch left both banks.

In these runs, a PSUM tile kept for a later read failed when a stage placed between its writing and that read made a tile on its bank, and held when that stage's tiles took other banks.

Read before the verdict: src/schedule.py:1-80, src/bitnet/blocks.py:1-60, src/common/exchange.py:1-80, src/schedule.py:80-130, src/common/arena.py:1-80, src/griffin/plan.py:1-60, src/bitnet/plan.py:1-80, src/griffin/proj.py:1-60, src/bitnet/up.py:1-80.
